# Will this change to a Trainium2 kernel pass its check?

The kernel runs 3 model parts in a row (qwen306, citri, f5) on the 8 cores of one Trainium2 chip. It is written with Tile and Bass and kept as a source tree under src/, which a build step joins into one file. The check builds it, runs it in the instruction-level simulator with the race detector on, and compares the outputs with a reference. The source before the change passes.

## The change

~~~diff
--- a/src/citri/gate.py
+++ b/src/citri/gate.py
@@ -1,5 +1,5 @@
 from concourse import mybir
-from src.common.exchange import all_gather
+from src.common.exchange import to_zero
 from src.common.order import Section
 from src.citri.config import COLS, CT, POSITIONS
 from src.citri.halo import blank_outside
@@ -53,7 +53,11 @@
         s.act.need(s.pe(m))
         m = s.act(nc.scalar.copy(t["y1n"][0:88, :], ar.bank16(0)[0:88, 0:768]))
         s.ends_at(m, t["y1n"], t["y1T"], c.ident, ar.psum[0])
-    all_gather(k, t["y1all"][0:88], t["y1n"][0:88, :], "R p f -> S p R f")
-    nc.sync.dma_start(out=out[0:512, :].rearrange("(r t) d -> t r d", t=64), in_=t["y1all"][0:64])
-    nc.sync.dma_start(out=out[512:640, :].rearrange("(r t) d -> t r d", t=16), in_=t["y1all"][72:88])
+    to_zero(k, t["y1all"][0:88], t["y1n"][0:88, :])
+    with k.tc.If(nc.sync.partition_id() == 0):
+        for r0, all8 in ((0, t["y1n"][:].unsqueeze(1)), (1, t["y1all"][:, 1:8])):
+            r1 = r0 + all8.shape[1]
+            for first, n, slot in ((0, 64, 0), (512, 16, 72)):
+                rows = out[first + n * r0 : first + n * r1, :]
+                nc.sync.dma_start(out=rows.rearrange("(r t) d -> t r d", t=n), in_=all8[slot : slot + n])
 
--- a/src/f5/mlp.py
+++ b/src/f5/mlp.py
@@ -1,5 +1,5 @@
 from concourse import mybir
-from src.common.exchange import all_gather
+from src.common.exchange import to_zero
 from src.common.order import Section
 from src.f5.config import GATE_A, GATE_M, HT, KT, SHIFT_M
 from src.f5.norm import modulated
@@ -65,7 +65,9 @@
         s.ends_at(last, f["hid"])
         s.ends_at(out, f["y2n"], f["y2T"], ar.psum[3], ar.psum[2], ar.psum[0], c.ident)
 def send_out(k):
-    f, out = k.f, k.outs[2]
-    all_gather(k, f["y2all"][:], f["y2n"][:], "R p f -> S p R f")
-    k.nc.sync.dma_start(out=out[:, :].rearrange("(r t) d -> t r d", t=64), in_=f["y2all"][:])
+    nc, f, out = k.nc, k.f, k.outs[2]
+    to_zero(k, f["y2all"][:], f["y2n"][:])
+    with k.tc.If(nc.sync.partition_id() == 0):
+        nc.sync.dma_start(out=out[0:64, :], in_=f["y2n"][:])
+        nc.sync.dma_start(out=out[64:512, :].rearrange("(r t) d -> t r d", t=64), in_=f["y2all"][:, 1:8])
 
~~~

## Review

The diff replaces all_gather with to_zero in src/citri/gate.py and src/f5/mlp.py and puts the output copies under an If that tests nc.sync.partition_id() == 0. Where are to_zero and all_gather defined, and which other places in src/ call them?

~~~text
$ grep -rnE 'to_zero|all_gather' src
src/citri/mix.py:2:from src.common.exchange import all_gather
src/citri/mix.py:104:    all_gather(k, t["parts"][:], t["part"][:], "R p f -> S p R f")
src/citri/gate.py:2:from src.common.exchange import all_gather
src/citri/gate.py:56:    all_gather(k, t["y1all"][0:88], t["y1n"][0:88, :], "R p f -> S p R f")
src/citri/halo.py:2:from src.common.exchange import all_gather
src/citri/halo.py:15:    all_gather(k, t["eA"][:, 1:17, :].rearrange("p (a r) x -> p a r x", a=2), t["eS"][:], "R p a x -> S p a R x")
src/qwen306/mlp.py:3:from src.common.exchange import to_zero
src/qwen306/mlp.py:62:    to_zero(k, q["y0all"][:], q["y0n"][:])
src/common/exchange.py:8:def all_gather(k, out, src, pattern):
src/common/exchange.py:12:def to_zero(k, out, src):
src/f5/mlp.py:2:from src.common.exchange import all_gather
src/f5/mlp.py:69:    all_gather(k, f["y2all"][:], f["y2n"][:], "R p f -> S p R f")
src/f5/setup.py:2:from src.common.exchange import all_gather
src/f5/setup.py:56:    all_gather(k, f["mod"][:].rearrange("p (r f) -> p r f", r=8), f["modS"][:], "R p f -> S p R f")
src/f5/attention.py:2:from src.common.exchange import all_gather, all_to_all
src/f5/attention.py:19:    all_gather(k, f["hA"][:].rearrange("p r k t -> p r (k t)"), f["hS"][:].rearrange("p k t -> p (k t)"), "R p f -> S p R f")
~~~

The grep places both helpers in src/common/exchange.py, with all_gather at line 8 and to_zero at line 12; to_zero has one caller so far, src/qwen306/mlp.py line 62. What does to_zero send, into which slots, on which engine, and which waits and semaphores does it use compared with all_gather?

~~~text
$ cat -n src/common/exchange.py | sed -n '1,60p'
1	from concourse import mybir
2	from concourse.replica_groups import CoreAddress, get_dma_mask_from_physical, logical_to_physical_core_id
3	ALL = [list(range(8))]
4	def all_to_all(k, pairs, pattern):
5	    with k.tc.collective(replica_groups=ALL, shared_outs=[out for out, _ in pairs], sems=1) as cc:
6	        inc = sum(cc.remote_dma_broadcast_einops(out, src, remote_sem=cc.sems[0], rearrange=pattern) for out, src in pairs)
7	        cc.wait_inc(cc.sems[0], inc, acquire=[out for out, _ in pairs])
8	def all_gather(k, out, src, pattern):
9	    with k.tc.collective(replica_groups=ALL, shared_outs=[out], sems=1) as cc:
10	        inc = cc.remote_dma_broadcast_einops(out, src, remote_sem=cc.sems[0], repeat=pattern)
11	        cc.wait_inc(cc.sems[0], inc, acquire=[out])
12	def to_zero(k, out, src):
13	    with k.tc.collective(replica_groups=ALL, shared_outs=[out], sems=1, stream="out") as cc:
14	        for arm in k.tc.SwitchCoreId([mybir.EngineType.Pool]):
15	            rank = arm.logical % 8
16	            me, zero = arm.pa.phys, logical_to_physical_core_id(arm.logical - rank, arm.node_id_4)
17	            if rank:
18	                mask = get_dma_mask_from_physical(me, zero)
19	                to = CoreAddress.from_physical(zero)
20	                cc.remote_dma(out[:, rank], src, remote_sem=cc.sems[0], pid=to.pnc, routing_id=to.rid, dma_engine_mask=mask)
21	            else:
22	                got = sum(get_dma_mask_from_physical(logical_to_physical_core_id(arm.logical + r, arm.node_id_4), zero).bit_count() for r in range(1, 8))
23	                cc.wait_entry_barrier(synchronizes=[out])
24	                cc.wait_inc(cc.sems[0], got, acquire=[out])
~~~

In to_zero at lines 12 to 24, nonzero ranks send to slot rank on core 0, and rank 0 waits for the entry barrier and the count; the collective names stream "out", which all_gather does not. How does the existing caller in src/qwen306/mlp.py, found at line 62 by the first grep, use the slots and the If?

~~~text
$ cat -n src/qwen306/mlp.py | sed -n '15,75p'
15	                item, loaded = k.stream.use(s, f"{w}{j}")
16	                wt = item.t[:].rearrange("p (k n) -> p k n", k=KT)
17	                s.pe.need(loaded, hid[j - 2] if j > 1 else None, silu[j - 2] if j > 1 else None)
18	                bank = ar.bank(2 * pair + j % 2)
19	                for h in range(4):
20	                    for kk in range(KT):
21	                        m = nc.tensor.matmul(bank[:, 128 * h : 128 * h + 128], wt[:, kk, 128 * h : 128 * h + 128], q["h2T"][:, kk, :], start=kk == 0, stop=kk == KT - 1)
22	                marks.append(s.pe(m))
23	                k.stream.free(s, f"{w}{j}", marks[-1])
24	            s.act.need(marks[0], hid[j - 2] if j > 1 else None)
25	            silu.append(s.act(nc.scalar.activation(q["sil"][:, j % 2, :], ar.bank(j % 2), ACT.Silu)))
26	            s.dve.need(marks[1], silu[j])
27	            hid.append(s.dve(nc.vector.tensor_tensor(out=flat(q["hidT"][:, 4 * j : 4 * j + 4, :]), in0=ar.bank(2 + j % 2), in1=q["sil"][:, j % 2, :], op=ALU.mult)))
28	            if j == 0:
29	                k.stream.pump(s, "down5")
30	                diagonals(k, s)
31	        item = [k.stream.use(s, f"down{j}") for j in range(GROUPS)]
32	        y, turned = [], None
33	        s.pe.need(hid[-1])
34	        for m8 in range(KT):
35	            bank = ar.bank(4 + m8 // 4)[:, 128 * (m8 % 4) : 128 * (m8 % 4) + 128]
36	            for kk in range(HT):
37	                s.pe.need(item[kk // 4][1])
38	                w = item[kk // 4][0].t[:].rearrange("p (k n) -> p k n", k=4)[:, kk % 4, 128 * m8 : 128 * m8 + 128]
39	                m = nc.tensor.matmul(bank, w, q["hidT"][:, kk, :], start=kk == 0, stop=kk == HT - 1)
40	            if m8 % 4 == 3:
41	                b = m8 // 4
42	                last = s.pe(m)
43	                s.dve.need(last)
44	                part = lambda name: flat(q[name][:, 4 * b : 4 * b + 4, :])
45	                y.append(s.dve(nc.vector.tensor_tensor(out=part("y0T"), in0=ar.bank(4 + b), in1=part("x2T"), op=ALU.add)))
46	        for kk in range(KT):
47	            s.pe.need(y[kk // 4])
48	            m = nc.tensor.transpose(ar.bank16(6)[:, 128 * kk : 128 * kk + 128], q["y0T"][:, kk, :], c.ident[:])
49	        turned = s.pe(m)
50	        s.act.need(turned)
51	        out = s.act(nc.scalar.copy(q["y0n"][:], ar.bank16(6)))
52	        for j in range(GROUPS):
53	            k.stream.free(s, f"down{j}", last)
54	        s.ends_at(marks[1], q["h2T"])
55	        s.ends_at(last, q["hidT"])
56	        s.ends_at(turned, q["y0T"], c.ident)
57	        s.ends_at(hid[-1], q["sil"], ar.psum[0], ar.psum[1])
58	        s.ends_at(y[1], q["x2T"], ar.psum[2])
59	        s.ends_at(out, q["y0n"], ar.psum[3])
60	def send_out(k):
61	    nc, q, out = k.nc, k.q, k.outs[0]
62	    to_zero(k, q["y0all"][:], q["y0n"][:])
63	    with k.tc.If(nc.sync.partition_id() == 0):
64	        for r0, all8 in ((0, q["y0n"][:].unsqueeze(1)), (1, q["y0all"][:, 1:8])):
65	            r1 = r0 + all8.shape[1]
66	            nc.sync.dma_start(out=out[384 + 64 * r0 : 384 + 64 * r1, :].rearrange("(r t) d -> t r d", t=64), in_=all8[0:64])
67	            for j, tile in enumerate((7, 0, 1, 2)):
68	                rows = out[128 * tile + 16 * r0 : 128 * tile + 16 * r1, :]
69	                nc.sync.dma_start(out=rows.rearrange("(r t) d -> t r d", t=16), in_=all8[64 + 16 * j : 80 + 16 * j])
~~~

The change names y1n, y1all, y2n and y2all as source and landing tiles of to_zero. Where is each of these tiles allocated and written in src/, and where is send_out called?

~~~text
$ grep -rnE 'y1n|y1all|y2n|y2all|y0n|y0all|send_out|stream|tc\.If|outs' src
src/citri/mix.py:55:            item, loaded = k.stream.use(s, f"cup{b}{g}")
src/citri/mix.py:75:        downs = [k.stream.use(s, f"cdown{b}{j}") for j in range(3)]
src/citri/mix.py:93:            k.stream.free(s, f"cup{b}{j}", gelu[j])
src/citri/mix.py:94:            k.stream.free(s, f"cdown{b}{j}", last)
src/citri/gate.py:5:from src.citri.halo import blank_outside
src/citri/gate.py:15:        (up0, _), (up1, _) = k.stream.use(s, f"cup{b}0"), k.stream.use(s, f"cup{b}1")
src/citri/gate.py:39:                conv_in = blank_outside(k, s, x1)
src/citri/gate.py:42:            k.stream.free(s, f"cup{b}{j}", last)
src/citri/gate.py:47:    k.stream.fill(("fdown0", "fdown3")[b])
src/citri/gate.py:49:    nc, t, c, ar, out = k.nc, k.t, k.consts, k.arena, k.outs[1]
src/citri/gate.py:54:        m = s.act(nc.scalar.copy(t["y1n"][0:88, :], ar.bank16(0)[0:88, 0:768]))
src/citri/gate.py:55:        s.ends_at(m, t["y1n"], t["y1T"], c.ident, ar.psum[0])
src/citri/gate.py:56:    all_gather(k, t["y1all"][0:88], t["y1n"][0:88, :], "R p f -> S p R f")
src/citri/gate.py:57:    nc.sync.dma_start(out=out[0:512, :].rearrange("(r t) d -> t r d", t=64), in_=t["y1all"][0:64])
src/citri/gate.py:58:    nc.sync.dma_start(out=out[512:640, :].rearrange("(r t) d -> t r d", t=16), in_=t["y1all"][72:88])
src/citri/plan.py:30:    "y1n": (22880, [P, 768], BF16),
src/citri/plan.py:31:    "y1all": (24416, [P, 8, 768], BF16),
src/citri/halo.py:26:def blank_outside(k, s, ready):
src/main.py:10:from src.f5.mlp import mlp as f5_mlp, send_out as f5_send_out
src/main.py:14:from src.qwen306.mlp import mlp, send_out
src/main.py:23:def tile_stack_qwen306_citri_f5_kernel(tc, ins, outs):
src/main.py:25:        k = Kit(tc, ins, outs, stack)
src/main.py:28:        k.stream.plan(qplan.loads(ins))
src/main.py:29:        k.stream.plan(cplan.loads(ins))
src/main.py:31:        k.stream.plan(fplan.loads(ins))
src/main.py:35:        k.stream.fill("up5")
src/main.py:40:        k.stream.fill("down3")
src/main.py:42:        k.stream.fill("fwo0")
src/main.py:44:        send_out(k)
src/main.py:54:        f5_send_out(k)
src/qwen306/start.py:12:        item = k.stream.pump(s, "wqkv", (nc.sync, nc.scalar, nc.scalar))
src/qwen306/start.py:37:    k.stream.fill("wo3")
src/qwen306/mlp.py:15:                item, loaded = k.stream.use(s, f"{w}{j}")
src/qwen306/mlp.py:23:                k.stream.free(s, f"{w}{j}", marks[-1])
src/qwen306/mlp.py:29:                k.stream.pump(s, "down5")
src/qwen306/mlp.py:31:        item = [k.stream.use(s, f"down{j}") for j in range(GROUPS)]
src/qwen306/mlp.py:51:        out = s.act(nc.scalar.copy(q["y0n"][:], ar.bank16(6)))
src/qwen306/mlp.py:53:            k.stream.free(s, f"down{j}", last)
src/qwen306/mlp.py:59:        s.ends_at(out, q["y0n"], ar.psum[3])
src/qwen306/mlp.py:60:def send_out(k):
(76 lines in all)
~~~

The caller in src/qwen306/mlp.py line 64 uses y0n unsqueezed plus slots 1 to 7 of y0all inside the same If; src/citri/plan.py lines 30 and 31 place y1n at 22880 and y1all at 24416, and the grep was cut short. Hazards so far: reuse of tile bytes, shared counts on stream "out", blocking order. In which order does src/main.py, listed by that grep, call the senders, and what lies between them?

~~~text
$ cat -n src/main.py | sed -n '1,60p'
1	from contextlib import ExitStack
2	from src.common.exchange import all_to_all
3	from src.common.kit import Kit
4	from src.citri import plan as cplan
5	from src.citri.gate import gate, turn_out
6	from src.citri.halo import edges
7	from src.citri.mix import mix
8	from src.f5 import plan as fplan
9	from src.f5.attention import attention as f5_attention, enter as f5_enter
10	from src.f5.mlp import mlp as f5_mlp, send_out as f5_send_out
11	from src.f5.setup import modulation
12	from src.qwen306 import plan as qplan
13	from src.qwen306.attention import attention
14	from src.qwen306.mlp import mlp, send_out
15	from src.qwen306.oproj import oproj, own_x
16	from src.qwen306.qkv import qkv
17	from src.qwen306.start import start, vectors
18	EIGHT = ("core_a", "core_b", "hbm")
19	def input_shard_spec():
20	    spec = {f"qwen306_w_{n}": (None, EIGHT) for n in "qkv"}
21	    spec |= {f"f5_w_{n}": (None, EIGHT) for n in ("q", "k", "v", "mod")}
22	    return spec | {f"f5_b_{n}": (EIGHT,) for n in ("q", "k", "v", "mod")}
23	def tile_stack_qwen306_citri_f5_kernel(tc, ins, outs):
24	    with ExitStack() as stack:
25	        k = Kit(tc, ins, outs, stack)
26	        k.q = k.arena.plan(qplan.TABLE, "q")
27	        k.t = k.arena.plan(cplan.TABLE, "c")
28	        k.stream.plan(qplan.loads(ins))
29	        k.stream.plan(cplan.loads(ins))
30	        k.f = k.arena.plan(fplan.TABLE, "f")
31	        k.stream.plan(fplan.loads(ins))
32	        start(k)
33	        qkv(k)
34	        own_x(k)
35	        k.stream.fill("up5")
36	        vectors(k)
37	        attention(k)
38	        all_to_all(k, [(k.q["mixA"][:, h].rearrange("p r h t -> p r (h t)"), k.q["mixS"][:, h].rearrange("p s h t -> p s (h t)")) for h in range(2)], "R p S f -> S p R f")
39	        oproj(k)
40	        k.stream.fill("down3")
41	        mlp(k)
42	        k.stream.fill("fwo0")
43	        edges(k)
44	        send_out(k)
45	        mix(k, 0)
46	        gate(k, 0)
47	        mix(k, 1)
48	        modulation(k)
49	        gate(k, 1)
50	        f5_enter(k)
51	        turn_out(k)
52	        f5_attention(k)
53	        f5_mlp(k)
54	        f5_send_out(k)
~~~

src/main.py shows send_out at line 44, turn_out at 51 and f5_send_out at 54, so with the change three to_zero collectives would name stream "out", with other collectives between them. Where in lib/concourse are stream, the entry barrier and remote_dma defined?

~~~text
$ grep -rnE 'wait_entry_barrier|def remote_dma|def collective|def wait_inc|stream: |stream=|class .*Collective' lib/concourse
(library or docs, not printed)
~~~

That grep pointed to stream parameters in lib/concourse/tile_rust.pyi lines 119 and 141 and in integration.py, and did not show the barrier rules or the definition of the collective. What do the pages in docs/ say of the entry barrier, its stream, and reuse of the source of a remote DMA?

~~~text
$ grep -rnE 'entry.barrier|stream=|remote_dma\b|shared_outs' docs
(library or docs, not printed)
~~~

The docs hit in programming-models/02-tile.md line 87 concerns writes by other cores into a tile: either the signal that permits them names the tile, or shared_outs of the collective does; stream and source reuse were not shown. In which library file are collective, wait_entry_barrier and the wait of remote_dma defined, and where are a stream's semaphores picked?

~~~text
$ grep -rnE 'def (wait_entry_barrier|remote_dma|wait_inc|_?entry_barrier\w*|_?\w*stream_(state|sems)\w*)\(|def collective\(|_collective_streams|_cc_stream|collective_(sems|slots)|entry_sems?\b' lib/concourse/tile.py
(library or docs, not printed)
~~~

The grep pointed to lib/concourse/tile.py, with collective at line 2266 and its slot taking at 2410. How do the entry signals, the stream and the ring of semaphores for one collective there order consecutive collectives of the same stream?

~~~text
$ cat -n lib/concourse/tile.py | sed -n '2290,2369p'
(library or docs, not printed)
~~~

Lines 2359 to 2369 of that library file ask for alternating barrier semaphores when transfers do not tie all cores; to_zero passes none, and, for a collective like this one, without entry= and not on HBM pairs, the first barrier step alone is high priority and has the shared memory. Hazard: an entry signal of a later to_zero may be early. Which byte offsets do the plan tables of src/ give y1all and y2all?

~~~text
$ grep -rnE '^ +"\w+": \([A-Z0-9 +*]+, \[|def plan|def ends_at|TABLE =|alternate|tile_critical|priority' src
src/citri/plan.py:3:TABLE = {
src/citri/plan.py:4:    "dg0": (53760, [P, 30, 128], BF16),
src/citri/plan.py:5:    "dg1": (61440, [P, 30, 128], BF16),
src/citri/plan.py:6:    "xc0": (4096, [P, 6, 96], BF16),
src/citri/plan.py:7:    "xc1": (5248, [P, 6, 96], BF16),
src/citri/plan.py:8:    "eS": (6400, [P, 2, EDGE], BF16),
src/citri/plan.py:9:    "eA": (6624, [P, 18, EDGE], BF16),
src/citri/plan.py:10:    "uf": (8576, [P, 6, 92], F32),
src/citri/plan.py:11:    "cen": (10784, [P, 6, 92], F32),
src/citri/plan.py:12:    "sq": (12992, [P, 6, 92], BF16),
src/citri/plan.py:13:    "nrm": (14112, [P, 6, 92], F32),
src/citri/plan.py:14:    "h": (70144, [P, 6, 92], BF16),
src/citri/plan.py:15:    "hid": (71264, [P, 12, 92], BF16),
src/citri/plan.py:16:    "yb": (16384, [P, 6, 92], F32),
src/citri/plan.py:17:    "x1": (18592, [P, 6, 92], F32),
src/citri/plan.py:18:    "sums": (20800, [P, 3, 12], F32),
src/citri/plan.py:19:    "sums16": (20960, [P, 12], BF16),
src/citri/plan.py:20:    "part": (20992, [P, 6], F32),
src/citri/plan.py:21:    "parts": (21024, [P, 8, 6], F32),
src/citri/plan.py:22:    "pool": (21216, [P, 6], F32),
src/citri/plan.py:23:    "pool16": (21248, [P, 6], BF16),
src/citri/plan.py:24:    "z16": (21280, [P, 1], BF16),
src/citri/plan.py:25:    "gate": (21312, [P, 6], F32),
src/citri/plan.py:26:    "lsh": (21344, [P, 2, 6], F32),
src/citri/plan.py:27:    "rs": (21408, [P, 1], F32),
src/citri/plan.py:28:    "diag": (21440, [P, 92], F32),
src/citri/plan.py:29:    "y1T": (21824, [P, 6, 88], BF16),
src/citri/plan.py:30:    "y1n": (22880, [P, 768], BF16),
src/citri/plan.py:31:    "y1all": (24416, [P, 8, 768], BF16),
src/qwen306/plan.py:3:TABLE = {
src/qwen306/plan.py:5:    "xT": (16384, [P, 2, 8, 128], BF16),
src/qwen306/plan.py:6:    "ropeA": (20480, [P, 8, 2, 128], BF16),
src/qwen306/plan.py:7:    "ropeB": (24576, [P, 8, 2, 128], BF16),
src/qwen306/plan.py:8:    "cos": (32768, [P, 8, 64], BF16),
src/qwen306/plan.py:9:    "sin": (33792, [P, 8, 64], BF16),
src/qwen306/plan.py:10:    "gain": (35840, [P, 256], BF16),
src/qwen306/plan.py:11:    "qk": (36864, [P, 2, 384], BF16),
src/qwen306/plan.py:12:    "t1": (38400, [P, 2, 384], BF16),
src/qwen306/plan.py:13:    "t2": (39936, [P, 2, 384], BF16),
src/qwen306/plan.py:14:    "rop": (41472, [P, 2, 384], BF16),
(102 lines in all)
~~~

The table in src/citri/plan.py puts y1all at 24416, and the cut listing did not reach the f5 table that src/main.py line 8 imports. Open hazard: the entry signal of the third collective may arrive at a core still waiting for the second. Where does the f5 table place y2n and y2all, and which f5 tiles lie in the same bytes?

~~~text
$ cat -n src/f5/plan.py | sed -n '1,60p'
1	from src.common.arena import BF16, F32, P
2	TABLE = {
3	    "cnat": (53760, [P, 2, 4, 32], BF16),
4	    "c32": (54272, [32, 2, 512], BF16),
5	    "cosT": (56320, [P, 512], BF16),
6	    "sinT": (57344, [P, 512], BF16),
7	    "turn": (58368, [P, P], BF16),
8	    "spread": (58624, [32, P], BF16),
9	    "th": (58880, [P, 8], F32),
10	    "sc16": (58912, [P, 8], BF16),
11	    "modS": (58944, [P, 6], F32),
12	    "mod": (58976, [P, 48], F32),
13	    "mod1": (59168, [P, 16], F32),
14	    "mb": (59232, [P, 16], F32),
15	    "bk8": (59296, [P, 1], F32),
16	    "rs": (59328, [P, 1], F32),
17	    "xb": (0, [P, 8, 64], F32),
18	    "cen": (2048, [P, 8, 64], F32),
19	    "nrm": (4096, [P, 8, 64], F32),
20	    "sq": (6144, [P, 8, 64], BF16),
21	    "hS": (7168, [P, 8, 64], BF16),
22	    "hA": (8192, [P, 8, 8, 64], BF16),
23	    "qb": (16384, [P, 3, 512], BF16),
24	    "t1": (59392, [P, 2, 512], BF16),
25	    "t2": (61440, [P, 2, 512], BF16),
26	    "qkT": (63488, [P, 2, 512], BF16),
27	    "V": (65536, [P, 4, 128], BF16),
28	    "diag": (66560, [P, 64], F32),
29	    "prob": (40960, [P, 2, 2, 512], BF16),
30	    "probT": (45056, [P, 2, 1024], BF16),
31	    "stat": (49152, [P, 32], F32),
32	    "mS": (49280, [P, 8, 64], BF16),
33	    "mA": (50304, [P, 8, 64], BF16),
34	    "x2": (51328, [P, 8, 64], F32),
35	    "h2": (66816, [P, 8, 64], BF16),
36	    "hid": (67840, [P, 16, 64], BF16),
37	    "y2T": (69888, [P, 8, 64], BF16),
38	    "y2n": (19456, [64, 1024], BF16),
39	    "y2all": (24416, [64, 8, 1024], BF16),
40	}
41	def loads(ins):
42	    def cut(a, b, k):
43	        return lambda t: t[:].rearrange("p (k n) -> p k n", k=k)[:, :, a:b]
44	    def rows(w):
45	        return w.rearrange("(k p) n -> p k n", p=P)
46	    out = [(f"fmod{j}", [(cut(0, 384, 8), rows(ins["f5_w_mod"][:, 384 * j : 384 * (j + 1)]))]) for j in range(2)]
47	    out.append(("fqkv", [(cut(128 * j, 128 * (j + 1), 8), rows(ins[f"f5_w_{n}"])) for j, n in enumerate("qkv")]))
48	    out += [(f"fwo{j}", [(cut(0, 1024, 4), rows(ins["f5_w_o"][512 * j : 512 * (j + 1), :]))]) for j in range(2)]
49	    out += [(f"fup{j}", [(cut(0, 512, 8), rows(ins["f5_w_up"][:, 512 * j : 512 * (j + 1)]))]) for j in range(4)]
50	    out += [(f"fdown{j}", [(cut(0, 1024, 4), rows(ins["f5_w_down"][512 * j : 512 * (j + 1), :]))]) for j in range(4)]
51	    return out
~~~

The f5 table puts y2n at 19456 and y2all at 24416, the offset of y1all; no other f5 tile starts between 24416 and 40960. So the last citri use of those bytes would be turn_out. Does src/common/arena.py, imported at line 1 there, make the third entry signal wait for anything later than the y1all reads?

~~~text
$ cat -n src/common/arena.py | sed -n '1,60p'
1	from concourse import mybir
2	BF16, F32 = mybir.dt.bfloat16, mybir.dt.float32
3	P = 128
4	SLOT = 8192
5	SLOTS = 16
6	KEEP = SLOT * SLOTS
7	WORK = KEEP + 6144
8	TOTAL = 207 * 1024
9	class Arena:
10	    def __init__(self, nc, stack):
11	        self.nc = nc
12	        self.base = (nc.sbuf_base + 31) // 32 * 32
13	        stack.enter_context(nc.sbuf_tensor("arena", [P, TOTAL], mybir.dt.uint8))
14	        self.placed = {}
15	        self.ring = [self.at(f"ring{i}", [P, SLOT // 2], BF16, i * SLOT) for i in range(SLOTS)]
16	        self.psum = [nc.alloc_psum_tensor(f"pair{i}", [P, 1024], F32) for i in range(4)]
17	    def at(self, name, shape, dtype, offset):
18	        size = 4 if dtype == F32 else 2
19	        for n in shape[1:]:
20	            size *= n
21	        assert offset + size <= TOTAL, (name, offset, size)
22	        t = self.nc.alloc_sbuf_tensor_at(name, list(shape), dtype, offset=self.base + offset)
23	        self.placed[name] = t
24	        return t
25	    def plan(self, table, prefix):
26	        return {n: self.at(f"{prefix}_{n}", shape, dtype, WORK + off) for n, (off, shape, dtype) in table.items()}
27	    def bank(self, i):
28	        return self.psum[i // 2][:, (i % 2) * 512 : (i % 2 + 1) * 512]
29	    def bank16(self, i):
30	        return self.bank(i).bitcast(BF16)
~~~

src/common/arena.py lines 17 to 26 place tiles at fixed offsets and set no wait there, so those lines make the third signal wait for nothing after the y1all reads. Still open: the exact placement of the signals by the scheduler, and the tables' remaining qwen306 rows. Does the check report the early entry signal as a semaphore race?

## Verdict

1. The change replaces two all_gather exchanges by to_zero, so stream "out" has three collectives (src/main.py lines 44, 51 and 54) where it had one.
2. Indexing: slots 1 to 7 come from y1all or y2all, and core 0 takes its own part from y1n or y2n. The row ranges agree with the old output, and src/qwen306/mlp.py lines 63 to 69 use the same form. No wrong value was seen.
3. Memory: y1n (22880) and y2n (19456, 2048 bytes) are disjoint. y1all and y2all share offset 24416, and shared_outs covers the landing.
4. Barrier counts: all_gather ties each core to the others by its data count. In to_zero (src/common/exchange.py lines 17 to 24) nonzero ranks only send to core 0 and wait for no data. The collective documentation asks for alternate_barrier_sems in that case, to keep a signal from being counted by the barrier just before; line 13 does not pass it.
5. A nonzero core past the second barrier can signal the third once its y1all use ends. The signal is high priority, and no f5 tile between starts in those bytes, so it likely runs ahead of the tying exchange of f5_attention. It can then meet a second-barrier wait on another core.
6. Open: the scheduled place of the signals, and the qwen306 tiles under y1all for the first pair. The early signal weighs most: semaphore race.

Forecast: semaphore race.

## The check

~~~text
tile_stack_qwen306_citri_f5.py: 27 modules, 1302 lines
E   concourse.bass_interp.WorkerRaceCondition: Worker process crashed during simulation: 1 (exit code 1), 2 (exit code 1), 3 (exit code 1), 4 (exit code 1), 5 (exit code 1), 6 (exit code 1), 7 (exit code 1)
E   Worker 1 raised bass_rust.SemaphoreRace: core 4 (I-5087) increments semaphore 254:monotonic_254 from 32 to 34 and is ordered neither after Pool (I-3854)'s wait for it >= 32 nor after core 0 (I-3847) (incremented it to 18), core 2 (I-3847) (incremented it to 20), core 1 (I-3847) (incremented it to 22), core 5 (I-3847) (incremented it to 24), core 6 (I-3847) (incremented it to 26), core 7 (I-3847) (incremented it to 28), core 4 (I-3847) (incremented it to 30), core 3 (I-3847) (incremented it to 32), which that wait counted: on hardware it may land first and be what that wait saw instead.
E   (The other workers' errors are in this exception's `raised`, and on stderr.)
1 failed
~~~

## Finding the cause

The check reported SemaphoreRace: core 4 instruction I-5087 increments semaphore 254 from 32 to 34 without order after the wait I-3854 for 32. The early entry signal was named as the hazard before. Which source lines does check.log give for I-5087, I-3854 and I-3847?

~~~text
$ grep -rnE 'I-5087|I-3854|I-3847|exchange\.py|SemaphoreRace' check.log
31:bass_rust.SemaphoreRace: core 1 (I-5087) increments semaphore 254:monotonic_254 from 34 to 36 and is ordered neither after Pool (I-3852)'s wait for it >= 32 nor after core 4 (I-3847) (incremented it to 18), core 2 (I-3847) (incremented it to 20), core 1 (I-3847) (incremented it to 22), core 5 (I-3847) (incremented i
47:bass_rust.SemaphoreRace: core 4 (I-5087) increments semaphore 254:monotonic_254 from 34 to 36 and is ordered neither after Pool (I-3856)'s wait for it >= 32 nor after core 1 (I-3847) (incremented it to 18), core 2 (I-3847) (incremented it to 20), core 5 (I-3847) (incremented it to 22), core 0 (I-3847) (incremented i
63:bass_rust.SemaphoreRace: core 4 (I-5087) increments semaphore 254:monotonic_254 from 34 to 36 and is ordered neither after Pool (I-3857)'s wait for it >= 32 nor after core 2 (I-3847) (incremented it to 18), core 1 (I-3847) (incremented it to 20), core 5 (I-3847) (incremented it to 22), core 0 (I-3847) (incremented i
79:bass_rust.SemaphoreRace: core 4 (I-5087) increments semaphore 254:monotonic_254 from 34 to 36 and is ordered neither after Pool (I-3858)'s wait for it >= 32 nor after core 3 (I-3847) (incremented it to 18), core 2 (I-3847) (incremented it to 20), core 1 (I-3847) (incremented it to 22), core 5 (I-3847) (incremented i
95:bass_rust.SemaphoreRace: core 4 (I-5087) increments semaphore 254:monotonic_254 from 32 to 34 and is ordered neither after Pool (I-3854)'s wait for it >= 32 nor after core 0 (I-3847) (incremented it to 18), core 2 (I-3847) (incremented it to 20), core 1 (I-3847) (incremented it to 22), core 5 (I-3847) (incremented i
111:bass_rust.SemaphoreRace: core 4 (I-5087) increments semaphore 254:monotonic_254 from 34 to 36 and is ordered neither after Pool (I-3853)'s wait for it >= 32 nor after core 5 (I-3847) (incremented it to 18), core 2 (I-3847) (incremented it to 20), core 1 (I-3847) (incremented it to 22), core 0 (I-3847) (incremented 
125:bass_rust.SemaphoreRace: Pool (I-3850) waits for semaphore $254 monotonic_254 >= 32, which can be met by core 6 (I-3847) (incremented it to 18), core 2 (I-3847) (incremented it to 20), core 1 (I-3847) (incremented it to 22), core 5 (I-3847) (incremented it to 24), core 0 (I-3847) (incremented it to 26), core 7 (I-3
140:E   Worker 1 raised bass_rust.SemaphoreRace: core 4 (I-5087) increments semaphore 254:monotonic_254 from 32 to 34 and is ordered neither after Pool (I-3854)'s wait for it >= 32 nor after core 0 (I-3847) (incremented it to 18), core 2 (I-3847) (incremented it to 20), core 1 (I-3847) (incremented it to 22), core 5 (I
~~~

The message names monotonic_254 with counts 18 to 34, which fits barrier increments of 2 by each core. How does lib/concourse/tile.py treat alternate_barrier_sems when it picks barrier semaphores and tokens?

~~~text
$ grep -rnE 'alternate_barrier_sems|_barrier_turn|barrier_sems\b' lib/concourse/tile.py
(library or docs, not printed)
~~~

check.log lines 31 to 111 repeat I-5087 against waits for 32 on Pool, and line 125, cut short, starts from such a wait; those lines gave no source lines. The grep pointed to lib/concourse/tile.py lines 2398 to 2421, where the turn is picked. Do the two sets of barrier semaphores alternate on a named stream, with nothing else altered?

~~~text
$ cat -n lib/concourse/tile.py | sed -n '2370,2440p'
(library or docs, not printed)
~~~

That range shows how the turn selects one of two barrier sets. The earlier grep also pointed to line 1917 of lib/concourse/tile.py, which couples alternation to an unnamed stream. Does that line change the treatment of semaphore slots for a named stream?

~~~text
$ cat -n lib/concourse/tile.py | sed -n '1900,1970p'
(library or docs, not printed)
~~~

Line 1917 of lib/concourse/tile.py concerns the signal-order key and folds alternation out for a named stream; with alternate_barrier_sems passed, lines 2417 to 2421 take two barrier sets in turn for each key. The printed counts fit the early signal. Does alternating the barrier semaphores in to_zero give each wait its own signals in the run?

The message names I-5087, which raises semaphore 254 from 32 to 34 without order after a Pool wait for 32. Eight increments of 2 by I-3847 lead from 16 to 32, so that wait is likely the second barrier of stream "out" and I-5087 the third signal. src/common/exchange.py line 13 opens the collective with one barrier set. In lines 14 to 24 nonzero ranks send to core 0 and wait for no data, so the body does not tie the cores to each other. A core past the second barrier may signal the third while another still waits for the second. The change set this off with to_zero in turn_out and f5_send_out; before it, line 62 of src/qwen306/mlp.py was the one caller of to_zero in src/.

~~~diff
--- a/src/common/exchange.py
+++ b/src/common/exchange.py
@@ -10,7 +10,7 @@
         inc = cc.remote_dma_broadcast_einops(out, src, remote_sem=cc.sems[0], repeat=pattern)
         cc.wait_inc(cc.sems[0], inc, acquire=[out])
 def to_zero(k, out, src):
-    with k.tc.collective(replica_groups=ALL, shared_outs=[out], sems=1, stream="out") as cc:
+    with k.tc.collective(replica_groups=ALL, shared_outs=[out], sems=1, stream="out", alternate_barrier_sems=True) as cc:
         for arm in k.tc.SwitchCoreId([mybir.EngineType.Pool]):
             rank = arm.logical % 8
             me, zero = arm.pa.phys, logical_to_physical_core_id(arm.logical - rank, arm.node_id_4)
~~~

The kernel likely passes. The second barrier counts on its own semaphore set, so the third signal cannot meet its wait. The third reuses the first set, and each core reaches it after the second barrier, which needs each core's signal sent after its first wait.

~~~text
tile_stack_qwen306_citri_f5.py: 27 modules, 1302 lines
Relative error of output 0 in the simulator: 2.983e-03
Relative error of output 1 in the simulator: 3.465e-03
Relative error of output 2 in the simulator: 4.288e-03
1 passed
~~~

## Why

The change made `turn_out` and `f5_send_out` call `to_zero` (src/common/exchange.py), so three collectives shared stream "out", opened on line 13 without alternating barrier semaphores. In `to_zero`, nonzero ranks send to core 0 and wait for no data. The first run raised SemaphoreRace: core 4's I-5087 raised semaphore 254 from 32 to 34, not ordered after a Pool wait for 32 that counted eight increments by I-3847. By these counts it was likely the third barrier's signal against the second barrier's wait. With `alternate_barrier_sems=True` on line 13 as the only further edit, the check passed, which bears this out. The runs do not isolate what let that signal come early. In these runs, one `to_zero` on "out" held without that flag, three failed without it, and three held with it.

Read before the verdict: src/common/exchange.py:1-60, src/qwen306/mlp.py:15-75, src/main.py:1-60, lib/concourse/tile.py:2290-2369, src/f5/plan.py:1-60, src/common/arena.py:1-60.
